# Will this change to a Trainium2 kernel pass its check?

The kernel runs 3 model parts in a row (pythia1b, helium, granmoe) on the 8 cores of one Trainium2 chip. It is written with Tile and Bass and kept as a source tree under src/, which a build step joins into one file. The check builds it, runs it in the instruction-level simulator with the race detector on, and compares the outputs with a reference. The source before the change passes.

## The change

~~~diff
--- a/src/helium/down.py
+++ b/src/helium/down.py
@@ -39,4 +39,5 @@
                 finish(k, s, e, nc.scalar, made.bank(e), made.out(e), done, aside)
     s.frees(done, *p.w_down, *p.hid)
     made.close()
+    return aside
 
--- a/src/pythia1b/plan.py
+++ b/src/pythia1b/plan.py
@@ -48,8 +48,8 @@
         self.y = [a("late", 6144 + 3072 * j, f"y{j}", [P, 8, HALF], BF, (0, 9)) for j in range(2)]
         self.own = [[a("small", 6144 + 768 * (1 - h) + 384 * j, f"own{h}{j}", shape, BF, (5, 11)) for j in range(2)] for h, shape in enumerate(([P, 2, Q], [P, HALF]))]
         self.seen = a("const", 1824, "seen", [1, 16], BF, (0, 1))
-        self.acc = [a("early", 29824, "acc0", [P, 4, HALF], F32, (10, 10)), a("early", 56320, "acc1", [P, 4, HALF], F32, (6, 6))]
-        self.first_rows = a("small", 384, "first_rows", [Q, 1, 256], BF, (10, 11))
+        self.acc = [a("early", 29824, "acc0", [P, 4, HALF], F32, (9, 10)), a("early", 56320, "acc1", [P, 4, HALF], F32, (6, 6))]
+        self.first_rows = a("small", 384, "first_rows", [Q, 1, 256], BF, (9, 11))
         self.rows = [a("mlp", 20480, "rows01", [Q, 8, 256], BF, (10, 11)), a("small", 8448, "rows1", [Q, 2, 1, 256], BF, (6, 11))]
         self.all_first_rows = k.nc.dram_tensor("all_first_rows", [Q, 8, 256], BF)
         self.late_rows = k.nc.dram_tensor("late_rows", [Q, 2, 8, 256], BF)
--- a/src/schedule.py
+++ b/src/schedule.py
@@ -108,29 +108,30 @@
         def odd_rows():
             gains.extend(helium_norm.gains(k, s, 1))
             totals.append(helium_norm.squares(k, s, 1, totals[0]))
-        between = {4: lambda _: early_tile(k, s, 0),
-                   5: lambda _: early_tile(k, s, 1),
-                   6: lambda _: early_tile(k, s, 2),
-                   7: lambda _: (odd_rows(), early_tile(k, s, 3)),
-                   9: lambda _: totals.append(helium_norm.root(k, s, totals[1])),
+        between = {4: lambda _: (early_tile(k, s, 0), early_tile(k, s, 1)),
+                   5: lambda _: early_tile(k, s, 2),
+                   6: lambda _: (early_tile(k, s, 3), early_tile(k, s, 4)),
+                   7: lambda _: (odd_rows(), early_tile(k, s, 5)),
+                   8: lambda _: early_tile(k, s, 6),
+                   9: lambda _: (totals.append(helium_norm.root(k, s, totals[1])), early_tile(k, s, 7)),
                    10: lambda _: rows.turn(k, s, p.own[LATE], (0, 1), p.rows[LATE], p.rows[LATE][:, :, 0]),
-                   11: lambda mark: (output.zeros(k, s, mark), early_tile(k, s, 4)),
-                   12: lambda _: early_tile(k, s, 5)}
+                   11: lambda mark: output.zeros(k, s, mark)}
         made = gate.products(k, s, gains, between)
         gate.finish(k, s, made, totals[2])
         nc.scalar.preload_act_table(ACT.Sqrt)
+    k.x.scatter_parts(p.recv[EARLY][0][:], p.part[EARLY][0][:])
     rows.send(k, p.late_rows, p.rows[LATE])
     with Section(k) as s:
-        down.early(k, s, 0, range(6, 8))
-    k.x.scatter_parts(p.recv[EARLY][0][:], p.part[EARLY][0][:])
-    with Section(k) as s:
         down.early(k, s, 1, range(4))
-        helium_down.grid(k, s)
+        fold.early_on_dve(k, s, 0)
+        wait(nc.sync, helium_down.grid(k, s))
+        rows.turn_half(k, s, p.own[EARLY][0], p.first_rows, nc.scalar)
     k.x.scatter_parts(k.he.recv24[:], k.he.part24[:])
+    rows.send_half(k, p.all_first_rows, p.first_rows)
+    rows.store(k, [ENG.SP], rows.both(nc.sync, [p.rows[LATE]], p.late_rows, k.outs[0][192:384, :]))
     with Section(k) as s:
         helium_down.tiles(k, s, (8, 10), (nc.scalar,))
         turned = keys.pairs(k, s, range(6))
-        fold.early_on_dve(k, s, 0)
         helium_down.tiles(k, s, (12, 14), (nc.scalar,))
         turned += keys.pairs(k, s, range(6, 12))
         helium_down.tiles(k, s, (9,))
@@ -156,7 +157,6 @@
     scalar = k.nc.scalar
     granmoe_project.seen(k)
     with Section(k) as s:
-        rows.turn_half(k, s, p.own[EARLY][0], p.first_rows, scalar)
         down.early(k, s, 1, (4,))
         h, squared = granmoe_norm.rows(k, s)
         wait(k.nc.sync, h)
@@ -167,9 +167,9 @@
         new, marks = granmoe_project.turn(k, s, there)
         folded = helium_fold.tile_on_dve(k, s, 0)
         down.early(k, s, 1, (7,))
-    rows.send_half(k, p.all_first_rows, p.first_rows)
     k.x.scatter_parts(p.recv[EARLY][1][:], p.part[EARLY][1][:])
-    rows.store(k, [ENG.SP], rows.both(k.nc.sync, [p.rows[LATE]], p.late_rows, out[0][192:384, :]))
+    rows.store(k, [ENG.SP], [(k.nc.sync, p.first_rows[:, 0], out[0][0:96, 0:256]),
+                            (k.nc.sync, p.all_first_rows[:, 1:8].rearrange("p r f -> p (r f)"), out[0][0:96, 256:])])
     with Section(k) as s:
         powers = granmoe_scores.emit(k, s, turned, *marks)
         rows.turn(k, s, he.own, (0,), he.rows[0], he.rows[0][:, :, 0], folded, engine=scalar)
@@ -188,8 +188,6 @@
         output.project(k, s, there)
     rows.send(k, he.all_rows[:, :, :, 128:256], he.rows[1])
     output.send(k)
-    rows.store(k, [ENG.SP], [(k.nc.sync, p.first_rows[:, 0], out[0][0:96, 0:256]),
-                            (k.nc.sync, p.all_first_rows[:, 1:8].rearrange("p r f -> p (r f)"), out[0][0:96, 256:])])
     with Section(k) as s:
         folded = fold.early(k, s, 1)
         warm.fill(k, s, 5)
~~~

## Review

The diff moves early_tile work forward, moves rows.turn_half, the DVE fold, rows.send_half, two rows.store calls and a scatter_parts, and widens the stages of acc0 and first_rows. What does src/schedule.py hold ahead of the changed sections, before the change?

~~~text
$ cat -n src/schedule.py | sed -n '1,80p'
1	from src.common import rows, setup, warm
2	from src.common.exchange import Exchange
3	from src.common.kernel import Kernel
4	from src.common.names import ACT, ENG
5	from src.common.order import Section, wait
6	from src.granmoe import keys, load as granmoe_load, mix as granmoe_mix, norm as granmoe_norm, output, project as granmoe_project
7	from src.granmoe import rotation, scores as granmoe_scores
8	from src.granmoe.plan import Plan as GranmoePlan
9	from src.helium import down as helium_down, fold as helium_fold, gate, load as helium_load, norm as helium_norm
10	from src.helium.plan import Plan as HeliumPlan
11	from src.pythia1b import down, fold, load, mix, norm, project, scores, tables, up
12	from src.pythia1b.config import EARLY, LATE
13	from src.pythia1b.plan import Plan as PythiaPlan
14	EVEN, ODD = range(0, 16, 2), range(1, 16, 2)
15	def run(tc, ins, outs):
16	    k = Kernel(tc, ins, outs)
17	    setup.place(k)
18	    k.py, k.he, k.gr = PythiaPlan(k), HeliumPlan(k), GranmoePlan(k)
19	    targets = [*k.py.recv[LATE], *k.py.recv[EARLY], *k.py.y, k.gr.y1, *k.he.recv, k.he.recv24, k.gr.recv, k.py.rows[EARLY]]
20	    with tc.manual_schedule():
21	        setup.early(k)
22	        first_loads(k)
23	        k.x = Exchange(k, [t[:] for t in targets] + [t[:, :, :, :] for t in (k.py.late_rows, k.he.all_rows)] + [k.py.all_first_rows[:, :, :]], 18)
24	        first_rows(k)
25	        attention_and_late_rows(k)
26	        late_exchange(k)
27	        granmoe(k, helium(k))
28	        ends(k)
29	        k.x.close()
30	    k.arena.close()
31	def first_loads(k):
32	    with Section(k) as s:
33	        load.rows(k, s)
34	        k.nc.scalar.preload_act_table(ACT.Sqrt)
35	        k.stream.batch(s, k.small[5], load.angles(k) + granmoe_load.angles(k), k.nc.scalar)
36	        k.stream.batch(s, k.small[0], k.vectors[0].loads(), k.nc.sync)
37	        k.stream.batch(s, k.small[1], k.vectors[1].loads(), k.nc.sync)
38	        wait(k.nc.gpsimd, k.mark["x", 2])
39	        s.frees(k.pool.up(k.nc.gpsimd.memset(k.py.seen[:], 0.0)), k.py.seen)
40	def first_rows(k):
41	    load.own_columns(k)
42	    with Section(k) as s:
43	        for name, marks in zip(("w_k", "w_q", "w_v"), (k.stream.run(s, w) for w in load.projections(k))):
44	            for i, mark in enumerate(marks):
45	                k.mark[name, i] = mark
46	        k.stream.run(s, load.weights(k))
47	        vectors, more = norm.emit(k, s)
48	        project.emit(k, s, vectors, more)
49	def attention_and_late_rows(k):
50	    p = k.py
51	    with Section(k) as s:
52	        k.stream.run(s, helium_load.gate_up(k, 0, range(4)))
53	        more = helium_load.gate_up(k, 0, range(4, 8), 1)
54	        k.stream.run(s, more[:4], 4)
55	        k.stream.run(s, more[4:], 2)
56	        rest = scores.emit(k, s)
57	        k.nc.scalar.preload_act_table(ACT.Gelu_apprx_tanh)
58	        late = up.Late(k, s)
59	        late.steps(2)
60	        project.turn_values(k, s)
61	        for one in rest:
62	            scores.divide(k, s, *one)
63	        late.steps(2)
64	        mix.turn(k, s, LATE)
65	        late.steps(2)
66	        mix.values(k, s, LATE)
67	        late.steps(1)
68	        mix.turn(k, s, EARLY)
69	        late.steps(1)
70	        mix.values(k, s, EARLY)
71	        late.finish()
72	        s.frees(k.mark["scores"], p.q, p.k)
73	    with Section(k) as s:
74	        tables.residual(k, s)
75	        rotation.spread(k, s)
76	    rotation.emit(k)
77	    with Section(k) as s:
78	        down.grid(k, s, LATE, EVEN)
79	    k.x.scatter_parts(p.recv[LATE][0][:], p.part[LATE][0][:])
80	    with Section(k) as s:
~~~

The moved calls rows.turn_half, rows.send_half and rows.store, and rows.send, which a scatter_parts now precedes, stand in src/common/rows.py by the import of src/schedule.py. What waits and engines does that file set for them?

~~~text
$ cat -n src/common/rows.py | sed -n '1,80p'
1	from src.common import evacuate, transpose
2	from src.common.names import P
3	Q = 96
4	def turn_half(k, s, own, rows, engine, *marks):
5	    bank = k.banks.next(s)
6	    done = transpose.into(k, bank, [(bank.b[0:Q, P * j:P * (j + 1)], own[:, j]) for j in range(2)], P, *marks)
7	    s.frees(evacuate.copy(k, engine, bank, done, rows[:, 0], bank.b[0:Q, 0:2 * P]), rows)
8	    s.frees(done, own)
9	def send_half(k, dst, src):
10	    k.x.send_home([dst[:, :, :]], lambda r: [(dst[:, r], src[:, 0])])
11	def turn(k, s, own, which, rows, out, *marks, engine=None):
12	    nc, n = k.nc, len(which)
13	    bank = k.banks.next(s)
14	    pairs = [(bank.b[0:Q, P * (n * t + i):P * (n * t + i + 1)], own[j][:, Q * t:Q * (t + 1)]) for t in range(2) for i, j in enumerate(which)]
15	    done = transpose.into(k, bank, pairs, P, *marks)
16	    src = bank.b[0:Q, 0:2 * P * n].rearrange("p (t f) -> p t f", t=2)
17	    there = evacuate.copy(k, engine or nc.vector, bank, done, out, src)
18	    s.frees(done, *(own[j] for j in which))
19	    s.frees(there, rows)
20	def send(k, dst, src):
21	    k.x.send_home([dst[:, :, :, :]], lambda r: [(dst[:, t, r, :], src[:, t, 0, :]) for t in range(2)])
22	def store(k, engines, stores):
23	    for _ in k.x.at_home(*engines):
24	        for queue, rows, out in stores:
25	            if len(rows.shape) == 3 and len(out.shape) == 2:
26	                out = out.rearrange("(t p) n -> p t n", p=Q)
27	            queue.dma_start(out=out, in_=rows)
28	def both(queue, own, rows, out):
29	    n = own[0].shape[-1]
30	    mine = [(queue, t[:, :, 0], out[:, n * i:n * (i + 1)]) for i, t in enumerate(own)]
31	    return [*mine, (queue, rows[:, :, 1:8].rearrange("p t r f -> p t (r f)"), out[:, n * len(own):])]
~~~

The diff runs fold.early_on_dve ahead of helium_down.grid's wait. On which engines does src/pythia1b/fold.py work, and which tiles does it read and release?

~~~text
$ cat -n src/pythia1b/fold.py | sed -n '1,80p'
1	from src.common import evacuate, fold
2	from src.common.names import ALU
3	from src.common.order import wait
4	from src.pythia1b.config import EARLY, LATE, Q, columns
5	def sums_on_dve(k, acc, recv):
6	    wait(k.nc.vector, k.mark.get("acc"))
7	    done, m = fold.parts_on_dve(k, acc, recv)
8	    return done, k.dve.up(k.nc.vector.tensor_tensor(out=acc[:, 0, :], in0=acc[:, 0, :], in1=acc[:, 1, :], op=ALU.add), after=m)
9	def late(k, s, j):
10	    nc, p = k.nc, k.py
11	    recv, out, acc = p.recv[LATE][j], p.own[LATE][j], p.acc[LATE]
12	    done, m = sums_on_dve(k, acc, recv)
13	    there = k.dve.up(nc.vector.scalar_tensor_tensor(out=out[:], in0=acc[:, 0, :], scalar=p.bias[:, j:j + 1], in1=p.xct[:, j, columns(LATE)], op0=ALU.add, op1=ALU.add), after=m)
14	    k.mark["acc"] = there
15	    s.frees(done, recv)
16	    s.frees(there, out, acc, p.bias, p.xct)
17	def early_on_dve(k, s, t):
18	    nc, p = k.nc, k.py
19	    recv, out, acc = p.recv[EARLY][t], p.own[EARLY][t], p.acc[EARLY]
20	    done, m = sums_on_dve(k, acc, recv)
21	    for j in range(2):
22	        there = k.dve.up(nc.vector.scalar_tensor_tensor(out=out[:, j], in0=acc[:, 0, Q * j:Q * (j + 1)], scalar=p.bias[:, j:j + 1], in1=p.xct[:, j, Q * t:Q * (t + 1)], op0=ALU.add, op1=ALU.add), after=m)
23	    k.mark["acc"] = there
24	    s.frees(done, recv)
25	    s.frees(there, out, acc, p.bias, p.xct)
26	def early(k, s, t):
27	    p = k.py
28	    recv, out = p.recv[EARLY][t], p.own[EARLY][t]
29	    for j in range(2):
30	        bank, rows = k.banks.next(s), slice(Q * j, Q * (j + 1))
31	        done = fold.parts(k, bank, bank.f[:, 0:Q], [recv[:, r, rows] for r in range(8)])
32	        there = evacuate.add_tensor(k, bank, done, out[:, j], bank.f[:, 0:Q], p.xct[:, j, Q * t:Q * (t + 1)], p.bias[:, j:j + 1])
33	    s.frees(done, recv)
34	    s.frees(there, out, p.bias, p.xct)
35	    return there
~~~

The diff calls down.early for tiles 0 to 7 between gate products and makes helium's grid return a mark. How does src/pythia1b/down.py order its banks, its writes and its frees?

~~~text
$ cat -n src/pythia1b/down.py | sed -n '1,80p'
1	from src.common import evacuate, matmul
2	from src.common.names import P
3	from src.common.order import wait
4	from src.pythia1b.config import EARLY, FF_TILES, HALF, HEAD_TILES, Q
5	LAST = 2
6	def operands(k, half, d, rows=slice(0, HALF)):
7	    p = k.py
8	    cols = slice(d * P, (d + 1) * P)
9	    pairs = [(p.w_o[:, m, cols], p.mix[half][:, m, rows]) for m in range(HEAD_TILES)]
10	    return pairs + [(p.w_down[f // 2][:, f % 2, cols], p.hid[half][f][:, rows]) for f in range(FF_TILES)]
11	def used(k, s, half, done):
12	    p = k.py
13	    s.frees(done, p.w_o, *p.w_down, p.mix[half], *p.hid[half])
14	def tiles(k, s, half, which):
15	    nc, p = k.nc, k.py
16	    for d in which:
17	        bank = k.banks.next(s)
18	        done = matmul.group(k, bank, bank.f[:, 0:HALF], operands(k, half, d))
19	        there = evacuate.copy(k, nc.scalar, bank, done, p.part[half][d % 2][:, d // 2, :], bank.f[:, 0:HALF])
20	        s.frees(there, p.part[half][d % 2])
21	    used(k, s, half, done)
22	    return done
23	def early(k, s, t, which):
24	    nc, part = k.nc, k.py.part[EARLY][t]
25	    for r in which:
26	        bank = k.banks.next(s)
27	        wait(nc.tensor, bank.free)
28	        for j in range(2):
29	            pairs = operands(k, EARLY, 2 * r + j, slice(Q * t, Q * (t + 1)))
30	            for i, (left, right) in enumerate(pairs):
31	                inst = nc.tensor.matmul(bank.f[:, Q * j:Q * (j + 1)], lhsT=left, rhs=right, start=i + j == 0, stop=i == len(pairs) - 1, skip_group_check=True)
32	        done = k.pe.up(inst)
33	        s.frees(evacuate.copy(k, nc.scalar, bank, done, part[:, r, :], bank.f[:, 0:HALF]), part)
34	    used(k, s, EARLY, done)
35	def grid(k, s, half, which):
36	    nc, p = k.nc, k.py
37	    made = matmul.Grid(k, s, len(which), HALF)
38	    pairs = [operands(k, half, d) for d in which]
39	    n = len(pairs[0])
40	    for c in range(n - LAST):
41	        for i, both in enumerate(pairs):
42	            made.add(i, *both[c])
43	    for i, both in enumerate(pairs):
44	        for c in range(n - LAST, n):
45	            inst = made.add(i, *both[c], c == n - 1)
46	        if i % 2:
47	            done, r = k.pe.up(inst), which[i - 1] // 2
48	            out, src = p.part[half][which[i] % 2][:, r:r + 2, :], made.bank(i).f[:, 0:2 * HALF].rearrange("p (i t) -> p i t", i=2)
49	            s.frees(evacuate.copy(k, nc.scalar if i // 2 % 2 else nc.vector, made.bank(i), done, out, src), p.part[half][which[i] % 2])
50	    used(k, s, half, done)
51	    made.close()
52	    return done
~~~

The added return aside stands at the end of a function of src/helium/down.py. Which function is it, and what is aside?

~~~text
$ cat -n src/helium/down.py | sed -n '1,80p'
1	from src.common import evacuate, matmul
2	from src.common.names import ALU, P
3	from src.common.order import wait
4	from src.helium.config import FF, LAST, ROWS
5	ONE_BY_ONE = 3
6	def operands(k, d):
7	    p = k.he
8	    return [(p.w_down[f // 2][0:n, f % 2, d * P:(d + 1) * P], p.hid[f][0:n]) for f, n in enumerate(FF)]
9	def last_rows(k, s, d, src, done):
10	    p, row = k.he, k.py.y[d % 2]
11	    wait(k.nc.vector, done)
12	    there = k.dve.up(k.nc.vector.scalar_tensor_tensor(out=p.part24[:, d, :], in0=row[:, d // 2, LAST], scalar=0.125, in1=src[:, LAST], op0=ALU.mult, op1=ALU.add))
13	    s.frees(there, p.part24, row)
14	    return there
15	def finish(k, s, d, engine, bank, src, *marks):
16	    part = k.he.part[d % 2]
17	    s.frees(evacuate.copy(k, engine, bank, list(marks), part[:, d // 2, :], src), part)
18	def tiles(k, s, which, engines=None):
19	    p, engines = k.he, engines or (k.nc.vector, k.nc.scalar)
20	    for i, d in enumerate(which):
21	        bank = k.banks.next(s)
22	        done = matmul.group(k, bank, bank.f[:, 0:ROWS], operands(k, d))
23	        finish(k, s, d, engines[i % len(engines)], bank, bank.f[:, 0:ROWS], done)
24	    s.frees(done, *p.w_down, *p.hid)
25	    return done
26	def grid(k, s):
27	    p, nc, made = k.he, k.nc, matmul.Grid(k, s, 8, ROWS)
28	    pairs, n, left = [operands(k, d) for d in range(8)], len(FF), []
29	    for c in range(n - ONE_BY_ONE):
30	        for d, both in enumerate(pairs):
31	            made.add(d, *both[c])
32	    for d, both in enumerate(pairs):
33	        for c in range(n - ONE_BY_ONE, n):
34	            inst = made.add(d, *both[c], c == n - 1)
35	        if d % 2:
36	            done = k.pe.up(inst)
37	            aside = [last_rows(k, s, e, made.out(e), done) for e in (d - 1, d)][1]
38	            for e in (d - 1, d):
39	                finish(k, s, e, nc.scalar, made.bank(e), made.out(e), done, aside)
40	    s.frees(done, *p.w_down, *p.hid)
41	    made.close()
~~~

How do Section, frees and wait of src/common/order.py record and order the releases?

~~~text
$ cat -n src/common/order.py | sed -n '1,80p'
1	class Count:
2	    def __init__(self, tc, name):
3	        self.name, self.sem = name, tc.alloc_semaphore(name)
4	        self.n = 0
5	        self.entry = 0
6	        self.seen = {}
7	    def up(self, inst, after=None, by=1):
8	        if after is not None and after[1] > after[0].entry:
9	            inst.wait_op(after[0].sem, after[1] - after[0].entry, "sem-ge")
10	        inst.then_inc(self.sem, by)
11	        self.n += by
12	        return self, self.n
13	def flat(marks):
14	    for mark in marks:
15	        if isinstance(mark, list):
16	            yield from flat(mark)
17	        elif mark is not None:
18	            yield mark
19	def wait(engine, *marks):
20	    for mark in flat(marks):
21	        count, value = mark
22	        if value > count.entry and value > count.seen.get(engine, 0):
23	            engine.wait_ge(count.sem, value - count.entry)
24	            count.seen[engine] = value
25	class Section:
26	    def __init__(self, k):
27	        self.k, self.done, self.last, self.constants = k, {}, {}, {}
28	    def __enter__(self):
29	        for count in self.k.counts:
30	            count.entry = count.n
31	            count.seen = {}
32	        self.guard = self.k.tc.tile_critical(done=self.done)
33	        self.guard.__enter__()
34	        self.banks = {}
35	        self.k.section = self
36	        return self
37	    def frees(self, mark, *tensors):
38	        count, value = mark
39	        assert value > count.entry, "a mark from before this section"
40	        for t in tensors:
41	            before = self.last.get((t.name, count.name))
42	            self.last[t.name, count.name] = (count, max(value, before[1] if before else 0), t)
43	    def __exit__(self, *exc):
44	        if exc[0] is None:
45	            for bank in self.banks.values():
46	                for mark in flat([bank.free]):
47	                    if mark[1] > mark[0].entry:
48	                        self.frees(mark, bank.tensor)
49	            for count, value, t in self.last.values():
50	                self.done.setdefault((count.sem, value - count.entry), []).append(t[:])
51	            for count in self.k.counts:
52	                if count.n > count.entry:
53	                    self.done.setdefault((count.sem, count.n - count.entry), [])
54	            if self.done:
55	                self.done[next(iter(self.done))].extend(t[:] for t in self.constants.values())
56	            self.k.section = None
57	        return self.guard.__exit__(*exc)
~~~

By the diff, acc0 stands in early at byte 29824. Which tiles does src/helium/plan.py place in early, with which lives?

~~~text
$ cat -n src/helium/plan.py | sed -n '1,60p'
1	from src.common.names import BF, F32, P
2	from src.helium.config import FF, LAST, ROWS, UNITS
3	class Plan:
4	    def __init__(self, k):
5	        a = k.arena.place
6	        self.w_gate = [a("early", 28160 * j, f"w_gate{j}", [P, 8, UNITS], BF, (3, 8)) for j in range(2)]
7	        self.w_up = [a("early", 28160 * j + 14080, f"h_w_up{j}", [P, 8, UNITS], BF, (3, 8)) for j in range(2)]
8	        self.w_down = [a("mlp", 8192 * (1 + i), f"h_w_down{i}", [P, 2, 2048], BF, (8, 9)) for i in range(3)]
9	        self.w_down.append(a("mlp", 32768, "h_w_down3", [P, 1, 2048], BF, (8, 9)))
10	        self.g = [a("early", 56320 + 768 * i, f"g{i}", [P, ROWS], F32, (8, 8)) for i in range(2)]
11	        self.u = [a("early", 57856 + 768 * i, f"u{i}", [P, ROWS], F32, (8, 8)) for i in range(2)]
12	        self.root = a("early", 59392, "root", [P, ROWS], F32, (8, 8))
13	        self.sq = [a("hm", 9216 + 1536 * i, f"sq{i}", [P, 4, ROWS], BF, (8, 8)) for i in range(2)]
14	        self.acc = [a("small", at, f"h_acc{i}", [P, 2, ROWS], F32, (8, 8)) for i, at in enumerate((9472, 1408))]
15	        self.sums = a("small", 11008, "h_sums", [P, ROWS], BF, (8, 8))
16	        self.h = [a("part", 3072 * j, f"h{j}", [P, 8, ROWS], BF, (8, 8)) for j in range(2)]
17	        self.hid = [a("hid", 384 * f, f"h_hid{f}", [P, ROWS], BF, (8, 9)) for f in range(len(FF))]
18	        self.part = [a("part", 3072 * j, f"h_part{j}", [P, 8, ROWS], BF, (9, 10)) for j in range(2)]
19	        self.recv = [a("late", 3072 * j, f"h_recv{j}", [P, 8, ROWS], BF, (9, 11)) for j in range(2)]
20	        n = LAST.stop - LAST.start
21	        self.part24 = a("hid", 2688, "h_part24", [P, 8, n], BF, (9, 10))
22	        self.recv24 = a("small", 11392, "h_recv24", [P, 8, n], BF, (0, 11))
23	        self.own24 = a("const", 1952, "h_own24", [P, n], BF, (0, 11))
24	        self.own = [a("small", 7680 + 384 * j, f"h_own{j}", [P, ROWS], BF, (10, 11)) for j in range(2)]
25	        self.rows = [a("mlp", 8192 + 512 * j, f"h_rows{j}", [96, 2, 1, P], BF, (10, 11)) for j in range(2)]
26	        self.all_rows = k.nc.dram_tensor("h_all_rows", [96, 2, 8, 2 * P], BF)
~~~

The early tiles, the grid and turn_half use banks. How does src/common/banks.py hand out banks while a grid holds some?

~~~text
$ cat -n src/common/banks.py | sed -n '1,40p'
1	from src.common.names import BF, F32, P
2	class Bank:
3	    def __init__(self, nc, i):
4	        self.tensor = nc.alloc_psum_tensor(f"bank{i}", [P, 512], F32)
5	        self.f = self.tensor[:]
6	        self.b = self.tensor[:].bitcast(BF)
7	        self.free = None
8	class Banks:
9	    def __init__(self, nc):
10	        self.ring = [Bank(nc, i) for i in range(8)]
11	    def next(self, section):
12	        bank = self.ring.pop(0)
13	        self.ring.append(bank)
14	        section.banks[bank.tensor.name] = bank
15	        return bank
16	    def hold(self, section, n):
17	        held = [self.next(section) for _ in range(n)]
18	        self.ring = [bank for bank in self.ring if bank not in held]
19	        return held
20	    def release(self, held):
21	        self.ring = self.ring + held
~~~

turn_half passes marks to transpose.into; the diff gives it none although DVE now writes own[EARLY][0] in the same section. What does transpose.into make PE wait for?

~~~text
$ cat -n src/common/transpose.py | sed -n '1,30p'
1	from src.common.order import wait
2	def into(k, bank, pairs, rows, *marks):
3	    nc = k.nc
4	    wait(nc.tensor, bank.free, *marks)
5	    for out, in_ in pairs:
6	        inst = nc.tensor.transpose(out, in_, k.use(k.ident)[0:rows, 0:rows])
7	    return k.pe.up(inst)
~~~

The banks a grid holds decide which bank the moved transpose takes. How does src/common/matmul.py hold banks, and what do add and close make PE wait for?

~~~text
$ cat -n src/common/matmul.py | sed -n '1,60p'
1	from src.common.names import P
2	from src.common.order import wait
3	def group(k, bank, out, pairs, *marks):
4	    nc = k.nc
5	    wait(nc.tensor, bank.free, *marks)
6	    last = len(pairs) - 1
7	    for i, (left, right) in enumerate(pairs):
8	        inst = nc.tensor.matmul(out, lhsT=left, rhs=right, start=i == 0, stop=i == last)
9	    return k.pe.up(inst)
10	class Grid:
11	    def __init__(self, k, s, count, cols, per=2):
12	        self.k, self.count, self.cols, self.per = k, count, cols, per
13	        self.banks = k.banks.hold(s, -(-count // per))
14	        self.empty = list(self.banks)
15	    def bank(self, i):
16	        return self.banks[i // self.per]
17	    def out(self, i, n=P):
18	        at = self.cols * (i % self.per)
19	        return self.bank(i).f[0:n, at:at + self.cols]
20	    def add(self, i, left, right, last=False):
21	        bank, nc = self.bank(i), self.k.nc
22	        start = bank in self.empty
23	        if start:
24	            self.empty.remove(bank)
25	            wait(nc.tensor, bank.free)
26	        return nc.tensor.matmul(self.out(i, left.shape[-1]), lhsT=left, rhs=right, start=start, stop=last, skip_group_check=True)
27	    def close(self):
28	        self.k.banks.release(self.banks)
~~~

bank.free of the early tiles comes from the evacuations that src/common/evacuate.py emits. Which mark does copy set as bank.free, and which waits does it put on the engine?

~~~text
$ cat -n src/common/evacuate.py | sed -n '1,30p'
1	from src.common.names import ALU
2	from src.common.order import wait
3	def copy(k, engine, bank, ready, out, in_):
4	    wait(engine, ready)
5	    if engine is k.nc.scalar:
6	        bank.free = k.act.up(engine.copy(out=out, in_=in_))
7	    else:
8	        bank.free = k.dve.up(engine.tensor_copy(out=out, in_=in_))
9	    return bank.free
10	def add_tensor(k, bank, ready, out, in_, other, column=None):
11	    nc = k.nc
12	    wait(nc.vector, ready)
13	    if column is None:
14	        inst = nc.vector.tensor_tensor(out=out, in0=in_, in1=other, op=ALU.add)
15	    else:
16	        inst = nc.vector.scalar_tensor_tensor(out=out, in0=in_, scalar=column, in1=other, op0=ALU.add, op1=ALU.add)
17	    bank.free = k.dve.up(inst)
18	    return bank.free
~~~

transpose.into lines 3 to 7 wait only for bank.free and marks; copy sets bank.free on ACT when its engine is nc.scalar, so the PE read of own[EARLY][0] may lack a wait for the DVE fold. Do the docs say whether tile_critical adds waits inside its body?

~~~text
$ grep -rnE 'tile_critical|manual_schedule' docs
(library or docs, not printed)
~~~

The docs page said that between the instructions of one section body Tile puts no waits. Is the PE read of own[EARLY][0] after the DVE fold in one section reported as a race?

## Verdict

1. The change puts fold.early_on_dve(0), helium_down.grid and rows.turn_half of own[EARLY][0] in one Section. Before, fold and turn stood in different sections, and Tile ordered them at the edge.
2. Between the instructions of one body Tile puts no waits. The fold writes own[EARLY][0] on DVE (src/pythia1b/fold.py line 22). turn_half gets no mark, so transpose.into line 4 makes PE wait for bank.free alone.
3. Banks: of the 8, the four early tiles take four and the grid holds the other four; the turn takes the bank of the first early tile, whose free is that tile's ACT copy (src/pythia1b/down.py line 33). That copy does not wait for DVE.
4. The returned aside is a DVE mark after the fold, but wait puts it on nc.sync; the grid's ACT copies wait for aside, and PE waits for none of those before the transposes. So nothing orders the DVE write before the PE read.
5. Memory: acc0 at early 29824 meets w_gate1, life (3, 8). The lives close this point.
6. Peers' recv writes and send_home order on Pool: not read in full, open, weighed small. Step 4 weighs most.

Forecast: data race.

## The check

~~~text
tile_stack_pythia1b_helium_granmoe.py: 49 modules, 1693 lines
E   concourse.bass_interp.WorkerRaceCondition: Worker process crashed during simulation: 1 (exit code 1)
E   Worker 1 raised bass_rust.RaceCondition: Single-core race (core 0)
E   WRITE(timed_kernel/own00_184) without proper synchronization with prior op READ(timed_kernel/own00_184) which is PE instruction #1204, but this WRITE is only synchronized with PE instructions through #1067.
E   Prior Instruction I-2548 :  PE Matmult wait:S[act]>=79 out=[dt.bfloat16@bank4_set:[[1024, 96], [1, 128]]] in=[dt.bfloat16@timed_kernel/ident_94_set:[[128, 128], [1, 128]], dt.bfloat16@timed_kernel/own00_184_set:[[192, 128], [1, 96]]] start_tensor_calc=True stop_tensor_calc=True is_transpose=True tile_size=(128, 128) tile_position=(0, 0)  layer=timed_kernel
E   Current Instruction I-2460 : DVE TensorScalarPtr wait:S[dve]>=194 out=[dt.bfloat16@timed_kernel/own00_184_set:[[192, 128], [1, 96]]] in=[dt.float32@timed_kernel/acc0_189_set:[[768, 128], [1, 96]], dt.float32@timed_kernel/bias_od_138_set:[[2, 128], [1, 1]], dt.bfloat16@timed_kernel/xct_142_set:[[768, 128], [1, 96]]] op0=AluOpType.add reverse0=False op1=AluOpType.add reverse1=False apply_transpose=False is_tensor_scalar_addr=False is_scalar_tensor_tensor=True is_tensor_tensor_scan=False negate_second_output=False  update:S[dve]++1 layer=timed_kernel
E   Prior READ AP: PhysicalAccessPattern(ap=[[192, 128], [1, 96]], offset=0, dtype=dt.bfloat16, dynamic_ap_info=None, memref='timed_kernel/own00_184', memsetref='timed_kernel/own00_184_set', shape_register=None, bass_ap=None)
E   Current WRITE AP: PhysicalAccessPattern(ap=[[192, 128], [1, 96]], offset=0, dtype=dt.bfloat16, dynamic_ap_info=None, memref='timed_kernel/own00_184', memsetref='timed_kernel/own00_184_set', shape_register=None, bass_ap=None)
E   Shadow view of prior READ:1434
E   Shadow view of current WRITE:1434
E   Prior Instruction Traceback:
E     File "test_sim_stack_pythia1b_helium_granmoe.py", line 1161, in test_tile_stack_pythia1b_helium_granmoe
E       _rtest()
E     File "test_sim_stack_pythia1b_helium_granmoe.py", line 867, in test_tile_stack_pythia1b_helium_granmoe
E       _ret = tile_stack_pythia1b_helium_granmoe_kernel(tc, ins, outs)
E     File "src/main.py:15, in tile_stack_pythia1b_helium_granmoe_kernel
E       schedule__run(tc, ins, outs)
E     File "src/schedule.py:27, in schedule__run
E       schedule__granmoe(k, schedule__helium(k))
E     File "src/schedule.py:128, in schedule__helium
E       common_rows__turn_half(k, s, p.own[pythia1b_config__EARLY][0], p.first_rows, nc.scalar)
E     File "src/common/rows.py:6, in common_rows__turn_half
E       done = common_transpose__into(k, bank, [(bank.b[0:common_rows__Q, common_names__P * j:common_names__P * (j + 1)], own[:, j]) for j in range(2)], common_names__P, *marks)
E     File "src/common/transpose.py:6, in common_transpose__into
E       inst = nc.tensor.transpose(out, in_, k.use(k.ident)[0:rows, 0:rows])
E   Current Instruction Traceback:
E     File "test_sim_stack_pythia1b_helium_granmoe.py", line 1161, in test_tile_stack_pythia1b_helium_granmoe
E       _rtest()
E     File "test_sim_stack_pythia1b_helium_granmoe.py", line 867, in test_tile_stack_pythia1b_helium_granmoe
E       _ret = tile_stack_pythia1b_helium_granmoe_kernel(tc, ins, outs)
E     File "src/main.py:15, in tile_stack_pythia1b_helium_granmoe_kernel
E       schedule__run(tc, ins, outs)
E     File "src/schedule.py:27, in schedule__run
E       schedule__granmoe(k, schedule__helium(k))
E     File "src/schedule.py:126, in schedule__helium
E       pythia1b_fold__early_on_dve(k, s, 0)
E     File "src/pythia1b/fold.py:22, in pythia1b_fold__early_on_dve
E       there = k.dve.up(nc.vector.scalar_tensor_tensor(out=out[:, j], in0=acc[:, 0, pythia1b_config__Q * j:pythia1b_config__Q * (j + 1)], scalar=p.bias[:, j:j + 1], in1=p.xct[:, j, pythia1b_config__Q * t:pythia1b_config__Q * (t + 1)], op0=common_names__ALU.add, op1=common_names__ALU.add), after=m)
E   caused by RuntimeError: in instruction I-2460: OpDebugInfo(OpDebugInfoData { op_name: None, tensorizer_id: None, filename: Some("tile_stack_pythia1b_helium_granmoe.py"), lineno: Some(1087), bass_funcname: Some("pythia1b_fold__early_on_dve"), kernel_name: Some("test_tile_stack_pythia1b_helium_granmoe:timed_kernel"), 
1 failed
~~~

## Finding the cause

The race detector answered yes: own[EARLY][0] is read by PE at src/common/transpose.py line 6 and written by DVE at src/pythia1b/fold.py line 22 with no order between them. Does handing the fold's mark to turn_half remove this race, and does another one show?

The message names own00: PE transpose #1204, made by rows.turn_half (src/schedule.py line 128), read it before DVE I-2460, the fold's write at src/pythia1b/fold.py line 22, which knows PE only up to #1067. The transpose waits for act >= 79 alone, the bank.free of transpose.into line 4. The change put fold.early_on_dve and turn_half into one Section, where Tile puts no waits between the instructions of the body, and handed turn_half no mark. Its line wait(nc.sync, helium_down.grid(k, s)) makes SP wait for the DVE mark, not PE. PE ran ahead to the transpose while the fold had still to write. In the old source the turn stood in a later Section, whose edge ordered it. The patch returns the fold's last DVE mark and makes PE wait for it.

~~~diff
--- a/src/pythia1b/fold.py
+++ b/src/pythia1b/fold.py
@@ -23,6 +23,7 @@
     k.mark["acc"] = there
     s.frees(done, recv)
     s.frees(there, out, acc, p.bias, p.xct)
+    return there
 def early(k, s, t):
     p = k.py
     recv, out = p.recv[EARLY][t], p.own[EARLY][t]
--- a/src/schedule.py
+++ b/src/schedule.py
@@ -123,9 +123,9 @@
     rows.send(k, p.late_rows, p.rows[LATE])
     with Section(k) as s:
         down.early(k, s, 1, range(4))
-        fold.early_on_dve(k, s, 0)
+        folded = fold.early_on_dve(k, s, 0)
         wait(nc.sync, helium_down.grid(k, s))
-        rows.turn_half(k, s, p.own[EARLY][0], p.first_rows, nc.scalar)
+        rows.turn_half(k, s, p.own[EARLY][0], p.first_rows, nc.scalar, folded)
     k.x.scatter_parts(k.he.recv24[:], k.he.part24[:])
     rows.send_half(k, p.all_first_rows, p.first_rows)
     rows.store(k, [ENG.SP], rows.both(nc.sync, [p.rows[LATE]], p.late_rows, k.outs[0][192:384, :]))
~~~

The kernel should build, and the race on own00 should be gone, since the transposes then wait on PE for the DVE count of the fold. The check likely passes; the order of the moved sends and stores was not read in full and could still show a fault.

~~~text
tile_stack_pythia1b_helium_granmoe.py: 49 modules, 1694 lines
Relative error of output 0 in the simulator: 3.685e-03
Relative error of output 1 in the simulator: 4.500e-03
Relative error of output 2 in the simulator: 4.597e-03
1 passed
~~~

The fix was run again with one part left out at a time (lines of the changed kernel):
- src/pythia1b/fold.py:26: needed; without it: E   concourse.bass_interp.WorkerRaceCondition: Worker process crashed during simulation: 3 (exit code 1), 4 (exit code 1), 5 (exit code 1), 7 (exit code 1)
- src/schedule.py:126: needed; without it: E   NameError: name 'folded' is not defined
- src/schedule.py:128: needed; without it: E   concourse.bass_interp.WorkerRaceCondition: Worker process crashed during simulation: 2 (exit code 1), 3 (exit code 1), 4 (exit code 1), 6 (exit code 1)

## Why

The change put fold.early_on_dve and rows.turn_half into one Section of src/schedule.py. DVE writes own[EARLY][0] at src/pythia1b/fold.py line 22, and PE transposes it at src/common/transpose.py line 6. turn_half got no mark, so the transpose waited for bank.free, an ACT count (act >= 79 in the message), and the detector raised RaceCondition on own00. With the fold's mark returned and handed to turn_half the check passed; with src/pythia1b/fold.py line 26 or src/schedule.py line 128 left out it failed with WorkerRaceCondition, the tile not printed.

In these runs, the transposes of own[EARLY][0] raced with the fold when both stood in one Section and PE had no wait for the fold's mark, and held when the fold stood in an earlier Section or PE waited for that mark.

Read before the verdict: src/schedule.py:1-80, src/common/rows.py:1-80, src/pythia1b/fold.py:1-80, src/pythia1b/down.py:1-80, src/helium/down.py:1-80, src/common/order.py:1-80, src/helium/plan.py:1-60, src/common/banks.py:1-40, src/common/transpose.py:1-30, src/common/matmul.py:1-60, src/common/evacuate.py:1-30.
